# Will this change to a Trainium2 kernel pass its check?

The kernel runs 3 model parts in a row (f5, fnetb, gmlpl) on the 8 cores of one Trainium2 chip. It is written with Tile and Bass and kept as a source tree under src/, which a build step joins into one file. The check builds it, runs it in the instruction-level simulator with the race detector on, and compares the outputs with a reference. The source before the change passes.

## The change

~~~diff
--- a/src/f5/front.py
+++ b/src/f5/front.py
@@ -5,7 +5,7 @@
     consts.fill(nc, s)
     early.turn(nc, s, arena.bank16(0, early.n), consts, consts.ready)
     s.wait(nc.gpsimd, consts.filled)
-    first = FirstNorm(nc, arena, s, b, consts)
+    first = FirstNorm(nc, arena, s, b, consts, 0)
     norms = [first.tile(0)]
     silu = modulate.silu_cond(nc, s, b, early)
     norms.append(first.tile(1))
@@ -14,11 +14,11 @@
     modulate.part(nc, s, b, b.w_near, b.near_part, arena.bank(0, modulate.NEAR, at=384))
     first.scale(1, norms[1])
     rope.turn(nc, arena, s, b, consts, rope.spread(nc, s, b))
-    s.keep(b.w_near[:, :], b.silu[:, :], b.silu16[:, :], b.x.all()[0], b.stats[:, :, :, :], b.mv[:, :, :], b.rstd[:, :, :], b.nbias[:, :, :],
-           by="pe act dve pool")
+    s.keep(b.w_near[:, :], b.silu[:, :], b.silu16[:, :], b.x.all()[0], by="pe act dve pool")
+    first.keep("act dve pool")
     s.keep(b.cs[:, :, :, :], b.cos2[:, :, :], b.sin2[:, :, :], *arena.banks(0, 6), by="pe act dve pool")
 def run_rest(nc, arena, s, b, consts, cols):
-    first, norms = FirstNorm(nc, arena, s, b, consts), {}
+    first, norms = FirstNorm(nc, arena, s, b, consts, 2), {}
     for a in range(2, KT):
         norms[a] = first.tile(a)
         if a > 2:
@@ -26,11 +26,12 @@
     for a in range(4):
         first.turn(a)
     first.scale(KT - 1, norms[KT - 1])
-    first.turn(4)
+    far = modulate.part(nc, s, b, b.w_far, b.far_part, arena.bank(1, 48 - modulate.NEAR, at=384))
+    first.turn(4, {1: far})
     first.turn(5)
-    modulate.part(nc, s, b, b.w_far, b.far_part, arena.bank(1, 48 - modulate.NEAR, at=384))
     cols.turn(nc, s, arena.bank16(2, cols.n, at=768), consts)
     consts.fill_rest(nc, s)
-    s.keep(b.w_far[:, :], b.silu16[:, :], *b.x.all(), b.stats[:, :, :, :], b.mv[:, :, :], b.rstd[:, :, :], b.nbias[:, :, :], by="pe act dve pool")
+    s.keep(b.w_far[:, :], b.silu16[:, :], *b.x.all(), by="pe act dve pool")
+    first.keep("act dve pool")
     s.keep(*arena.banks(*range(8)), by="pe act dve")
 
--- a/src/f5/ln1.py
+++ b/src/f5/ln1.py
@@ -2,23 +2,26 @@
 from src.f5.config import EPS, KD, KT
 BY_DVE = (5,)
 class FirstNorm:
-    def __init__(self, nc, arena, s, b, consts):
+    def __init__(self, nc, arena, s, b, consts, base):
         self.nc, self.arena, self.s, self.b, self.consts = nc, arena, s, b, consts
-        self.ready = [None] * KT
+        self.ready, self.base, self.small = [None] * KT, base, b.small[base > 0]
     def tile(self, a):
-        nc, s, b = self.nc, self.s, self.b
-        norm = Norm(nc, s, EPS, b.stats[:, a, :, :], b.mv[:, a, :], b.rstd[:, a, :], self.consts.minus_half[:, :])
+        nc, s, b, n = self.nc, self.s, self.b, a - self.base
+        stats, mv, rstd, _ = self.small
+        norm = Norm(nc, s, EPS, stats[:, n, :, :], mv[:, n, :], rstd[:, n, :], self.consts.minus_half[:, :])
         for j in range(2):
             norm.part(j, b.x[a][:, j * 512 : (j + 1) * 512])
         norm.finish()
         return norm
     def scale(self, a, norm):
-        b = self.b
+        b, nbias = self.b, self.small[3][:, a - self.base, :]
         if a in BY_DVE:
             self.ready[a] = norm.by_dve(b.x[a], b.x[a])
         else:
-            norm.bias(b.nbias[:, a, :])
-            self.ready[a] = norm.by_act(b.x[a], b.x[a], b.nbias[:, a, :])
+            norm.bias(nbias)
+            self.ready[a] = norm.by_act(b.x[a], b.x[a], nbias)
+    def keep(self, by):
+        self.s.keep(*(t[(slice(None),) * len(t.shape)] for t in self.small), by=by)
     def turn(self, a, free={}):
         nc, s, b = self.nc, self.s, self.b
         s.wait(nc.tensor, self.ready[a])
--- a/src/f5/plan.py
+++ b/src/f5/plan.py
@@ -26,11 +26,13 @@
         lay(Region(*zones["f5"]), y0=([32, 8, 768], BF16))
         lay(Region(zones["fnet"][0] + 46 * 1024, 8 * 1024), y0_half=([64, 8, 384], BF16))
         lay(Region(*zones["front"]), y0_rest=([OWN, 8, 256], BF16))
-        lay(Region(zones["front"][0] + 47 * 1024, 2048), near=([128, 8, 16], F32), far=([128, 8, 32], F32))
+        lay(Region(zones["front"][0] + 47 * 1024, 2048), near=([128, 8, 16], F32), far=([128, 8, 32], F32),
+            stats_b=([128, 4, 2, 6], F32), mv_b=([128, 4, 2], F32), rstd_b=([128, 4, 1], F32), nbias_b=([128, 4, 1], F32))
         lay(Region(zones["fnet"][0] + 4096, 3072), cos2=([128, KT, 128], BF16), sin2=([128, KT, 128], BF16))
         lay(Region(*zones["f5"]), cs=([128, 2, KT, 32], BF16), cosT=([128, T], BF16), sinT=([128, T], BF16), near_part=([128, 16], F32), far_part=([128, 32], F32), _free=([128, 32], BF16),
             x_own=([OWN, D], BF16), gates=([OWN, 2, D], F32),
-            nbias=([128, KT, 1], F32), mod=([128, 48], F32), modT=([48, 128], F32),
-            silu=([128, 1], F32), silu16=([128, 1], BF16), stats=([128, KT, 2, 6], F32), mv=([128, KT, 2], F32),
-            rstd=([128, KT, 1], F32), negmax16=([128, 2 * KT], BF16), rsum=([128, 3, 1], F32))
+            nbias=([128, 2, 1], F32), mod=([128, 48], F32), modT=([48, 128], F32),
+            silu=([128, 1], F32), silu16=([128, 1], BF16), stats=([128, 2, 2, 6], F32), mv=([128, 2, 2], F32),
+            rstd=([128, 2, 1], F32), negmax16=([128, 2 * KT], BF16), rsum=([128, 3, 1], F32))
+        self.small = ((self.stats, self.mv, self.rstd, self.nbias), (self.stats_b, self.mv_b, self.rstd_b, self.nbias_b))
 
~~~

## Review

The diff moves the statistics tiles into a split set, self.small, and passes first.turn(4) a mapping {1: far}. This look reads src/f5/ln1.py around the hunk: how does turn use the mapping free?

~~~text
$ cat -n src/f5/ln1.py | sed -n '1,60p'
1	from src.common.norm import Norm
2	from src.f5.config import EPS, KD, KT
3	BY_DVE = (5,)
4	class FirstNorm:
5	    def __init__(self, nc, arena, s, b, consts):
6	        self.nc, self.arena, self.s, self.b, self.consts = nc, arena, s, b, consts
7	        self.ready = [None] * KT
8	    def tile(self, a):
9	        nc, s, b = self.nc, self.s, self.b
10	        norm = Norm(nc, s, EPS, b.stats[:, a, :, :], b.mv[:, a, :], b.rstd[:, a, :], self.consts.minus_half[:, :])
11	        for j in range(2):
12	            norm.part(j, b.x[a][:, j * 512 : (j + 1) * 512])
13	        norm.finish()
14	        return norm
15	    def scale(self, a, norm):
16	        b = self.b
17	        if a in BY_DVE:
18	            self.ready[a] = norm.by_dve(b.x[a], b.x[a])
19	        else:
20	            norm.bias(b.nbias[:, a, :])
21	            self.ready[a] = norm.by_act(b.x[a], b.x[a], b.nbias[:, a, :])
22	    def turn(self, a, free={}):
23	        nc, s, b = self.nc, self.s, self.b
24	        s.wait(nc.tensor, self.ready[a])
25	        for k in range(KD):
26	            s.wait(nc.tensor, free.get(k))
27	            out = self.arena.bank16(k, 128, at=a * 128)
28	            last = nc.tensor.transpose(out, b.x[a][:, k * 128 : (k + 1) * 128], self.consts.eye)
29	        return s.up("pe", last)
~~~

turn waits on the tensor engine for free.get(k) before transpose k into bank16(k, 128, at=a*128), so key 1 guards bank 1. The diff's modulate.part writes into arena.bank(1, 48 - NEAR, at=384). This look asks what modulate.part returns and which engines write and read that bank.

~~~text
$ cat -n src/f5/modulate.py | sed -n '1,60p'
1	from concourse import mybir
2	from src.f5.config import KD
3	ALU, ACTF, AX = mybir.AluOpType, mybir.ActivationFunctionType, mybir.AxisListType
4	NEAR = 2 * KD
5	def silu_cond(nc, s, b, cols):
6	    cond = cols.col("cond")
7	    s.wait(nc.scalar, cols.ready)
8	    s.wait(nc.vector, s.up("act", nc.scalar.activation(b.silu[:, :], cond, ACTF.Tanh, scale=0.5)))
9	    s.wait(nc.vector, s.up("dve", nc.vector.tensor_scalar(b.silu[:, :], b.silu[:, :], 1.0, 0.5, ALU.add, ALU.mult)))
10	    return s.up("dve", nc.vector.tensor_tensor(b.silu16[:, :], b.silu[:, :], cond, ALU.mult))
11	def part(nc, s, b, w, dst, out):
12	    for j in range(dst.shape[1]):
13	        last = nc.tensor.matmul(out[:, j : j + 1], w[:, j * 128 : (j + 1) * 128], b.silu16[:, :], start=True, stop=True)
14	    s.wait(nc.vector, s.up("pe", last))
15	    return s.up("dve", nc.vector.tensor_copy(dst[:, :], out), dst[:, :])
16	def total(nc, s, b, every, first, bias, scale):
17	    dst = b.mod[:, first : first + every.shape[2]]
18	    s.wait(nc.vector, s.up("dve", nc.vector.tensor_reduce(dst, every[:, :, :].rearrange("p r c -> p c r"), AX.X, ALU.add)))
19	    s.wait(nc.vector, s.up("dve", nc.vector.tensor_tensor(dst, dst, bias, ALU.add)))
20	    return s.up("dve", nc.vector.tensor_scalar_add(b.mod[:, scale : scale + KD], b.mod[:, scale : scale + KD], 1.0))
21	def turn_gates(nc, s, b, early, consts, out):
22	    s.wait(nc.tensor, total(nc, s, b, b.far, NEAR, early.col("b_mod", NEAR, 48 - NEAR), 32))
23	    s.wait(nc.vector, s.up("pe", nc.tensor.transpose(out, b.mod[:, :], consts.eye32)))
24	    s.up("dve", nc.vector.tensor_copy(b.modT[:, :], out), b.modT[:, :])
25	def gates(nc, b, scratch):
26	    nc.scalar.dma_start(out=scratch[:, :], in_=b.modT[:, :])
27	    for i, m in enumerate((2, 5)):
28	        row = scratch[8 * m : 8 * m + 8, :].rearrange("k p -> (k p)")
29	        nc.scalar.dma_start(out=b.gates[:, i, :], in_=row.partition_broadcast(b.gates.shape[0]))
~~~

modulate.part (lines 11-15) has the tensor engine write out, the vector engine copy it to dst, and it returns a dve mark, so far is that copy. Its lines 11-15 hold no s.wait on its w, dst or silu16. This look, from arena.bank in the diff, asks where bank, bank16 and banks place bytes.

~~~text
$ cat -n src/common/arena.py | sed -n '1,60p'
1	from concourse import mybir
2	F32, BF16 = mybir.dt.float32, mybir.dt.bfloat16
3	BANK = 512
4	def nbytes(shape, dtype):
5	    n = 4 if dtype == F32 else 2
6	    for s in shape[1:]:
7	        n *= s
8	    return (n + 31) // 32 * 32
9	class Region:
10	    def __init__(self, at, size):
11	        self.at, self.end, self.next = at, at + size, at
12	    def take(self, shape, dtype):
13	        at = self.next
14	        self.next += nbytes(shape, dtype)
15	        assert self.next <= self.end, f"region overflows by {self.next - self.end} bytes"
16	        return at
17	class Arena:
18	    def __init__(self, nc, size):
19	        self.nc = nc
20	        block = nc.alloc_sbuf_tensor("arena", [128, size], mybir.dt.uint8)
21	        self.base, self.size = nc.lookup_mloc(block).addr, size
22	        self.psum = [nc.alloc_psum_tensor(f"banks{i}", [128, 2 * BANK], F32) for i in range(4)]
23	    def place(self, name, at, shape, dtype=BF16):
24	        assert 0 <= at and at + nbytes(shape, dtype) <= self.size, (name, at)
25	        return self.nc.alloc_sbuf_tensor_at(name, list(shape), dtype, offset=self.base + at)
26	    def bank(self, b, cols=BANK, rows=128, at=0):
27	        at += (b % 2) * BANK
28	        return self.psum[b // 2][:rows, at : at + cols]
29	    def bank16(self, b, cols=2 * BANK, rows=128, at=0):
30	        at += (b % 2) * 2 * BANK
31	        return self.psum[b // 2][:, :].bitcast(BF16)[:rows, at : at + cols]
32	    def banks(self, *numbers):
33	        return [self.psum[i][:, :] for i in sorted({b // 2 for b in numbers})]
~~~

The memory side is unanswered: the diff places stats_b, mv_b, rstd_b and nbias_b beside near and far in a 2048-byte region of the front zone. This look, from the plan.py hunk, asks what else lies in the front zone and how lay and Region place tiles.

~~~text
$ cat -n src/f5/plan.py | sed -n '1,60p'
1	from src.common.arena import BF16, F32, Region
2	from src.common.pieces import Cols, Rows
3	from src.f5.config import D, E, FF, KD, KF, KT, OWN, T
4	class Buffers:
5	    def __init__(self, arena, zones):
6	        def lay(region, **tensors):
7	            for name, (shape, dtype) in tensors.items():
8	                setattr(self, name, arena.place("f5_" + name, region.take(shape, dtype), shape, dtype))
9	        def rest(region):
10	            return Region(region.next, region.end - region.next)
11	        region = Region(*zones["ffn"])
12	        self.w_up = Cols(arena, region, "f5_w_up", [128, KD, FF], 4)
13	        self.w_down = Rows(arena, region, "f5_w_down", [128, KF, D], 4)
14	        self.w_o = Rows(arena, Region(*zones["proj"]), "f5_w_o", [128, KD, D], 2)
15	        front = Region(*zones["front"])
16	        lay(front, wq=([128, KD, 128], BF16), wk=([128, KD, 128], BF16), wv=([128, KD, 128], BF16), hT=([128, KD, T], BF16))
17	        region = rest(front)
18	        self.x = Rows(arena, region, "f5_x", [128, KT, D], 3)
19	        lay(region, w_near=([128, 2 * D], BF16), w_far=([128, 4 * D], BF16))
20	        lay(rest(front), qraw=([128, T], BF16), kraw=([128, T], BF16), rot=([128, T], BF16), rot2=([128, T], BF16),
21	            q0=([128, T], BF16), q1=([128, T], BF16), k0=([128, T], BF16), k1=([128, T], BF16),
22	            v=([128, KT, 2, E + 1], BF16), pT=([128, 2, KT, T // 2], BF16),
23	            mix=([128, KT, 128], BF16), mixT=([128, T], BF16), mixR=([128, KD, OWN], BF16))
24	        lay(rest(front), hidT=([128, KF, OWN], BF16), y=([OWN, 768], BF16), y_rest=([OWN, 256], BF16))
25	        lay(Region(*zones["front"]), rows=([128, 2 * D], BF16), x1=([OWN, D], F32), xn1=([OWN, D], BF16), h2T=([128, KD, OWN], BF16))
26	        lay(Region(*zones["f5"]), y0=([32, 8, 768], BF16))
27	        lay(Region(zones["fnet"][0] + 46 * 1024, 8 * 1024), y0_half=([64, 8, 384], BF16))
28	        lay(Region(*zones["front"]), y0_rest=([OWN, 8, 256], BF16))
29	        lay(Region(zones["front"][0] + 47 * 1024, 2048), near=([128, 8, 16], F32), far=([128, 8, 32], F32))
30	        lay(Region(zones["fnet"][0] + 4096, 3072), cos2=([128, KT, 128], BF16), sin2=([128, KT, 128], BF16))
31	        lay(Region(*zones["f5"]), cs=([128, 2, KT, 32], BF16), cosT=([128, T], BF16), sinT=([128, T], BF16), near_part=([128, 16], F32), far_part=([128, 32], F32), _free=([128, 32], BF16),
32	            x_own=([OWN, D], BF16), gates=([OWN, 2, D], F32),
33	            nbias=([128, KT, 1], F32), mod=([128, 48], F32), modT=([48, 128], F32),
34	            silu=([128, 1], F32), silu16=([128, 1], BF16), stats=([128, KT, 2, 6], F32), mv=([128, KT, 2], F32),
35	            rstd=([128, KT, 1], F32), negmax16=([128, 2 * KT], BF16), rsum=([128, 3, 1], F32))
~~~

The bank question is answered: arena.py 26-31 places bank 1 at=384 at bytes 3584-3712 of psum[0] and turn(4) in bank 1 at 3072-3328, without overlap. The plan.py lines show near and far in the front zone, with other f5 tiles (lines 15-25 and 28), but not the tiles that other parts place there. This look, from the shrunk tiles and zones, asks who else uses those tiles and where the zones start.

~~~text
$ grep -rnE '\.stats|\.mv\b|\.rstd|\.nbias|\.small\b|FirstNorm|zones|Region\(|b\.far\b|b\.near\b|front\.run|run_rest|w_far' src
src/gmlpl/norm.py:6:    norm = Norm(nc, s, EPS, g.stats[0:ROWS, :, :], g.mv[0:ROWS, :], g.rstd[0:ROWS, :], consts.minus_half[0:ROWS, :])
src/gmlpl/norm.py:16:    s.keep(g.xcat[:, :], g.stats[:, :, :], g.mv[:, :], g.rstd[:, :], consts.minus_half[:, :], by="dve pool")
src/gmlpl/plan.py:4:    def __init__(self, arena, zones, behind):
src/gmlpl/plan.py:8:        lay(Region(behind, zones["ffn"][0] + zones["ffn"][1] - behind), w_v=([128, KD, MINE], BF16), w_u=([128, KD, MINE], BF16), w_out=([128, KF, D], BF16),
src/gmlpl/plan.py:11:        lay(Region(*zones["act"]), hT=([128, KD, T], BF16), v=([128, KT, MINE], BF16), vn=([128, KT, MINE], BF16), uT=([128, KF, T], BF16),
src/gmlpl/plan.py:13:        lay(Region(*zones["fnet"]), xcat=([128, D], BF16), xn=([ROWS, D], BF16), xall=([128, KT, D], BF16), recv0=([128, D], BF16), recv1=([128, D], BF16),
src/schedule.py:37:    stream.load([(b.w_near[:, :], w_mod[:, 0 : 2 * D]), x[2], (b.w_far[:, :], w_mod[:, 2 * D :])])
src/schedule.py:72:    const = Region(*ZONES["const"])
src/schedule.py:86:        with open_to(tc, b.near[:, :, :], b.far[:, :, :], sems=2) as cc:
src/schedule.py:88:                front.run(nc, arena, s, b, consts, early)
src/schedule.py:89:            gather_columns(cc, b.near, b.near_part)
src/schedule.py:91:                front.run_rest(nc, arena, s, b, consts, cols)
src/schedule.py:92:            gather_columns(cc, b.far, b.far_part, 1)
src/schedule.py:111:            s.keep(b.far[:, :, :], b.mod[:, :], early.cols[:, :], consts.raw[:, :], *arena.banks(6), by="pe dve")
src/common/norm.py:6:        self.parts, self.mv, self.rstd, self.minus_half = parts, mv, rstd, minus_half
src/common/norm.py:10:        nc, s, mv = self.nc, self.s, self.mv
src/common/norm.py:14:        self.ready = s.up("pool", nc.gpsimd.tensor_tensor(self.rstd, mv[:, 1:2], self.minus_half, ALU.pow))
src/common/norm.py:17:        ins = self.nc.vector.tensor_scalar(out, x, self.mv[:, 0:1], self.rstd, ALU.subtract, ALU.mult)
src/common/norm.py:21:        self.biased = self.s.up("dve", self.nc.vector.tensor_scalar(out, self.mv[:, 0:1], -1.0, self.rstd, ALU.mult, ALU.mult))
src/common/norm.py:24:        return self.s.up("act", self.nc.scalar.activation(out, x, ACTF.Identity, bias=bias, scale=self.rstd))
src/fnetb/norm1.py:6:    norm.bias(f.nbias[:, :])
src/fnetb/norm1.py:8:    scaled = (norm.by_dve(f.zn[:, lo], f.z[:, lo]), norm.by_act(f.zn[:, hi], f.z[:, hi], f.nbias[:, :]))
src/fnetb/layer.py:11:    norm = Norm(nc, s, EPS, f.stats[:, :, :], f.mv[:, :], f.rstd[:, :], consts.minus_half[:, :])
src/fnetb/layer.py:21:    s.keep(f.z[:, :], f.zn[:, :], f.res[:, :], f.stats[:, :, :], f.mv[:, :], f.rstd[:, :], f.nbias[:, :], f.ga[:, :], f.bab[:, :],
src/fnetb/norm2.py:7:    norm = Norm(nc, s, EPS, f.stats2[:, :, :], f.mv2[:, :], f.rstd2[:, :], consts.minus_half[:, :])
src/fnetb/norm2.py:18:        last = s.up("dve", nc.vector.scalar_tensor_tensor(out16[:, at], f.z[:, at], f.rstd2[:, :], f.bb[:, at], ALU.mult, ALU.add), *((out16,) if i == 0 else ()))
src/fnetb/norm2.py:21:    s.keep(f.recv[0][:, :], f.recv[1][:, :], f.stats2[:, :, :], f.mv2[:, :], f.rstd2[:, :], consts.minus_half[:, :], f.z[:, :], f.gb[:, :], f.bb[:, :], by="dve pool")
src/fnetb/norm2.py:24:    s.wait(nc.gpsimd, s.up("pool", nc.gpsimd.tensor_scalar(f.x2[:, :], f.z[:, :], f.rstd2[:, :], None, ALU.mult)))
src/fnetb/norm2.py:26:    s.keep(f.z[:, :], f.rstd2[:, :], f.bb[:, :], by="pool")
src/fnetb/plan.py:5:    def __init__(self, arena, zones):
src/fnetb/plan.py:9:        first, second = Region(*zones["fnet"]), Region(*zones["ffn"])
src/fnetb/plan.py:13:        lay(Region(zones["f5"][0], 4096), ct_rows=([128, 2, SLOTS * 128], BF16), ct_turn=([128, 2, SLOTS, 128], BF16))
src/fnetb/plan.py:14:        lay(Region(*zones["proj"]), rows=([128, 5 * D], BF16), ga=([128, D], BF16), gb=([128, D], BF16), bb=([128, D], BF16))
src/fnetb/plan.py:15:        lay(Region(*zones["act"]), x0=([128, SLOTS, HALF_D], BF16), mixp0=([128, HALF_D], BF16), mixp1=([128, HALF_D], BF16),
src/fnetb/plan.py:19:        lay(Region(*zones["front"]), _y0=([128, 2 * HALF_FF], BF16), x2=([128, D], F32), bab=([128, D], F32), _free=([128, D], F32),
src/fnetb/plan.py:21:        lay(Region(*zones["small"]), stats=([128, 2, 6], F32), mv=([128, 2], F32), rstd=([128, 1], F32), nbias=([128, 1], F32),
src/fnetb/plan.py:23:        self.ct = arena.place("fn_ct", zones["ct"][0], [128, SLOTS, 2, MINE], BF16)
src/f5/tail.py:6:    norm = Norm(nc, s, EPS, b.stats[0:OWN, 0, :, :], b.mv[0:OWN, 0, :], b.rstd[0:OWN, 0, :], consts.minus_half[0:OWN, :])
src/f5/tail.py:14:    s.keep(b.stats[:, :, :, :], b.mv[:, :, :], b.rstd[:, :, :], b.nbias[:, :, :], consts.minus_half[:, :], by="pe act dve pool")
src/f5/norm2.py:8:    norm.bias(b.nbias[0:OWN, 0, :])
(68 lines in all)
~~~

The grep shows tail.py 6 and norm2.py 8 using index 0 of the shrunk tiles, and schedule.py 86-92 opening b.near and b.far for gathers around front.run and run_rest; its list was cut, and zone starts were not shown. This look, from those schedule.py lines, asks what surrounds both front phases.

~~~text
$ cat -n src/schedule.py | sed -n '1,80p'
1	from concourse import bass, mybir
2	from src.common.arena import F32, Arena, Region
3	from src.common.columns import Columns
4	from src.common.consts import Consts
5	from src.common.exchange import gather_columns, gather_halves, open_to, scatter_columns, scatter_rows, share_tokens, stored_by_first, to_first, to_sibling
6	from src.common.section import Sections
7	from src.common.stream import Stream, chunks
8	from src.common.warm import Pulse, keep_warm
9	from src.f5 import attention, front, modulate, project, tail
10	from src.f5.config import BLOCK, D, WARM_MIX, WARM_MOD
11	from src.f5.plan import Buffers
12	from src.fnetb import layer as fnet
13	from src.fnetb import loads, norm2, tables, vectors
14	from src.fnetb.config import WARM_END as FN_WARM_END
15	from src.fnetb.config import WARM_MIX as FN_WARM_MIX
16	from src.fnetb.config import WARM_SHARE, WARM_SPREAD, WARM_STEP
17	from src.fnetb.plan import Buffers as FnetBuffers
18	from src.gmlpl import gate, total
19	from src.gmlpl import norm as gm_norm
20	from src.gmlpl import project as gm_project
21	from src.gmlpl import tables as gm_tables
22	from src.gmlpl.config import MINE, WARM_PARTS
23	from src.gmlpl.plan import Buffers as GmlpBuffers
24	ORDERED = (mybir.EngineType.PE, mybir.EngineType.Activation, mybir.EngineType.DVE, mybir.EngineType.Pool, mybir.EngineType.SP)
25	K = 1024
26	ZONES = dict(ffn=(0, 64 * K), fnet=(64 * K, 54 * K), proj=(118 * K, 16 * K), front=(134 * K, 49 * K), f5=(183 * K, 15 * K + 512), small=(198 * K + 512, 512), const=(199 * K, 5 * K), ct=(204 * K, 2 * K), act=(158 * K, 25 * K))
27	def first_loads(nc, stream, b, early, cols, consts, ins):
28	    x = [(dst, chunks(ins["f5_x"][256 * (2 - i) : 256 * (3 - i), :])) for i, dst in enumerate(b.x.all())]
29	    cs = [(b.cs[:, i, 2 * a : 2 * a + 2, :], chunks(ins["f5_" + n][256 * (2 - a) : 256 * (3 - a), :])) for i, n in enumerate(("cos", "sin")) for a in range(3)]
30	    names = [("b_q", "f5_b_q"), ("b_k", "f5_b_k"), ("b_v", "f5_b_v")] + [(f"{v}_a{i}", f"fnetb_{v}_a{i}") for i in (0, 1) for v in "gb"] + [("g_g", "gmlpl_g_a0"), ("g_b", "gmlpl_b_a0")]
31	    names += [("b_up", "f5_b_up"), ("b_up0", "fnetb_b_m0up"), ("b_up1", "fnetb_b_m1up")]
32	    stream.load([*consts.early(nc), x[0], x[1]])
33	    stream.together([early.load("cond", ins["f5_cond"][0, :]), early.load("b_mod", ins["f5_b_mod"])], nc.scalar)
34	    w_mod = ins["f5_w_mod"]
35	    stream.together(cs)
36	    stream.together([cols.load(name, ins[src]) for name, src in names], nc.scalar)
37	    stream.load([(b.w_near[:, :], w_mod[:, 0 : 2 * D]), x[2], (b.w_far[:, :], w_mod[:, 2 * D :])])
38	    stream.load([(dst[:, :, :], chunks(ins["f5_w_" + n])) for n, dst in (("q", b.wq), ("k", b.wk), ("v", b.wv))])
39	    stream.load(consts.late(nc))
40	def own_rows(b, ins, me):
41	    return [(b.x_own[BLOCK * i : BLOCK * (i + 1), :], ins["f5_x"][bass.ds(me * BLOCK + 256 * (2 - i), BLOCK), :]) for i in range(3)]
42	def crossed(recv, part):
43	    return [(recv[0:64, :], part[64:, :]), (recv[64:, :], part[0:64, :])]
44	def blocks_of(out, rows, n):
45	    return [(out[256 * (n - 1 - k) : 256 * (n - k), :].rearrange("(c i) d -> i c d", i=BLOCK), rows[BLOCK * k : BLOCK * (k + 1), :, :]) for k in range(n)]
46	def y0_moves(b):
47	    return [(lambda r: b.y0_half[:, r, :], b.y[0:64, 384:]), (lambda r: b.y0[:, r, :], b.y[64:, :]), (lambda r: b.y0_rest[:, r, :], b.y_rest[:, :])]
48	def y0_shared(out, x):
49	    late = out[256:, :].rearrange("(b j h i) d -> h b i j d", b=2, j=4, h=2)
50	    return [(late[h, 1 - n][:, :, 0:384], x[64 * h + 32 * n : 64 * h + 32 * n + 32, :, :]) for h in range(2) for n in range(2)]
51	def y0_sent(out, b):
52	    early = [(out[0:256, 0:768].rearrange("(c i) d -> i c d", i=BLOCK), b.y0[:, :, :])]
53	    return early + blocks_of(out[256:, 384:768], b.y0_half, 2) + blocks_of(out[:, 768:], b.y0_rest, 3)
54	def gmlp_loads(stream, g, own, ins, me):
55	    w = ins["gmlpl_w_in0"]
56	    for row in (g.bv, g.bpos, g.bout):
57	        stream.tc.nc.gpsimd.memset(row[:, :], 0.0)
58	    wp = ins["gmlpl_w_pos0"].rearrange("(c u q) t -> u c q t", c=8, u=2)
59	    bp = ins["gmlpl_b_pos0"].rearrange("(c u q) o -> o u c q", c=8, u=2)
60	    stream.together([(g.wp_rows[:, u, :], wp[u]) for u in range(2)])
61	    stream.load([(g.w_v[:, :, :], chunks(w[:, bass.ds(me * MINE + 3072, MINE)])), (g.w_u[:, :, :], chunks(w[:, bass.ds(me * MINE, MINE)]))])
62	    stream.load([(g.bv[0:1, :], ins["gmlpl_b_in0"][bass.ds(me * MINE + 3072, MINE)].unsqueeze(0))])
63	    stream.load([own.load("b_u", ins["gmlpl_b_in0"][bass.ds(me * MINE, MINE)])])
64	    stream.load([(dst[:, :], ins["gmlpl_" + n].partition_broadcast(128)) for n, dst in (("g_s0", g.gs), ("b_s0", g.bs))])
65	    stream.together([(g.bpos[0:1, u * 128 : (u + 1) * 128], bp[:, u]) for u in range(2)])
66	    stream.load([(g.w_out[:, :, :], chunks(ins["gmlpl_w_out0"])), (g.bout[0:1, :], ins["gmlpl_b_out0"].unsqueeze(0))])
67	def run(tc, ins, outs):
68	    nc = tc.nc
69	    ins = {k: v[(slice(None),) * len(v.shape)] for k, v in ins.items()}
70	    outs = [v[:, :] for v in outs]
71	    arena = Arena(nc, 206 * K)
72	    const = Region(*ZONES["const"])
73	    consts = Consts(arena, const)
74	    early = Columns(arena, const, "early", [("cond", 1), ("b_mod", 48)])
75	    parts = [("b_q", 1), ("b_k", 1), ("b_v", 1)] + [(f"{v}_a{i}", 6) for i in (0, 1) for v in "gb"]
76	    cols = Columns(arena, const, "vectors", parts + [("g_g", 8), ("g_b", 8), ("b_up", 16), ("b_up0", 12), ("b_up1", 12)])
77	    own = Columns(arena, const, "own", [("b_u", 3)])
78	    b = Buffers(arena, ZONES)
79	    f = FnetBuffers(arena, ZONES)
80	    g = GmlpBuffers(arena, ZONES, 36 * K)
~~~

Zones are now shown: front starts at 134K with 49K, and act overlaps it from 158K to 183K; the run sequence itself was past the printed lines. This look continues in schedule.py from line 80: what runs around front.run and run_rest?

~~~text
$ cat -n src/schedule.py | sed -n '81,135p'
81	    sections, stream = Sections(tc), Stream(tc)
82	    scratch = nc.dram_tensor("gate_rows", [48, 128], F32)
83	    weights = [loads.weights(f, ins, i) for i in range(2)]
84	    with tc.manual_schedule(engines=set(ORDERED)):
85	        first_loads(nc, stream, b, early, cols, consts, ins)
86	        with open_to(tc, b.near[:, :, :], b.far[:, :, :], sems=2) as cc:
87	            with sections.open("front", "pe act dve pool") as s:
88	                front.run(nc, arena, s, b, consts, early)
89	            gather_columns(cc, b.near, b.near_part)
90	            with sections.open("front", "pe act dve pool") as s:
91	                front.run_rest(nc, arena, s, b, consts, cols)
92	            gather_columns(cc, b.far, b.far_part, 1)
93	            keep_warm(nc, arena, sections, consts, 7, WARM_MOD, cols=128, at=384)
94	        with open_to(tc, b.mixR[:, :, :]) as cc:
95	            stream.hold()
96	            stream.load(b.w_o.loads(ins["f5_w_o"]) + b.w_up.loads(ins["f5_w_up"]) + b.w_down.loads(ins["f5_w_down"]))
97	            with sections.open("project", "pe act dve pool") as s:
98	                project.run(nc, arena, s, b, early, cols, consts, stream)
99	            nc.gpsimd.memset(b.rows[:, :], 0.0)
100	            stream.together([(b.rows[0:1, n * D : (n + 1) * D], ins[w].unsqueeze(0)) for n, w in enumerate(("f5_b_o", "f5_b_down"))])
101	            me = nc.sync.partition_id()
102	            stream.together(own_rows(b, ins, me))
103	            with sections.open("attention", "pe act dve pool") as s:
104	                attention.attend(nc, arena, b, consts, cols, s, project.late)
105	            stream.together(loads.token_tables(f, ins, me, 2 * (me // 2) + (me + 1) % 2))
106	            stream.hold()
107	            stream.load(weights[0])
108	            scatter_columns(cc, b.mixR, b.mixT)
109	        with sections.open("gates", "pe dve") as s:
110	            modulate.turn_gates(nc, s, b, early, consts, arena.bank(6, 128, rows=48))
111	            s.keep(b.far[:, :, :], b.mod[:, :], early.cols[:, :], consts.raw[:, :], *arena.banks(6), by="pe dve")
112	        modulate.gates(nc, b, scratch)
113	        with sections.open("permute", "pool") as s:
114	            tables.permute(nc, s, f)
115	        keep_warm(nc, arena, sections, consts, 4, WARM_MIX)
116	        with open_to(tc, f.x0[:, :, :], f.xp[64:, :], sems=3) as cc:
117	            with sections.open("tail", "pe act dve pool") as s:
118	                tail.run(nc, arena, s, b, consts, cols, stream)
119	            nc.gpsimd.memset(f.rows[:, :], 0.0)
120	            stream.together(vectors.load(f, ins, 0))
121	            with sections.open("vectors0", "pe act dve") as s:
122	                tables.turn(nc, arena, s, f, consts, 6)
123	                vectors.spread(nc, arena, s, f, consts)
124	            with sections.open("rest", "pe dve") as s:
125	                tail.rest(nc, arena, s, b, consts)
126	            to_sibling(tc, cc, [[(f.xp[64:, :], b.y[0:64, :])]])
127	            share_tokens(tc, cc, f.x0, b.y[0:64, :], 2, block=True)
128	        nc.vector.tensor_copy(f.xp[0:64, :], b.y[0:64, :])
129	        stream.together(vectors.load(f, ins, 1))
130	        stream.hold()
131	        stream.load(weights[1])
132	        for i in range(2):
133	            y0 = (b.y0[:, :, :], b.y0_rest[:, :, :], b.y0_half[:, :, :]) if i == 0 else ()
134	            with open_to(tc, *(r[:, :] for r in f.mixr), *y0, sems=5 if i == 0 else 3, tied=False) as cc:
135	                with sections.open(f"mixed{i}", "pe act dve") as s:
~~~

This look reads the Norm class that the diff's ln1.py imports, since mv, rstd and stats change tiles: does any of its methods count on shared state, and which engine writes and reads each statistics tile?

~~~text
$ cat -n src/common/norm.py | sed -n '1,40p'
1	from concourse import mybir
2	ALU, ACTF = mybir.AluOpType, mybir.ActivationFunctionType
3	class Norm:
4	    def __init__(self, nc, s, eps, parts, mv, rstd, minus_half):
5	        self.nc, self.s, self.eps = nc, s, eps
6	        self.parts, self.mv, self.rstd, self.minus_half = parts, mv, rstd, minus_half
7	    def part(self, j, x):
8	        self.last = self.s.up("dve", self.nc.vector.bn_stats(out=self.parts[:, j, :], in_=x))
9	    def finish(self):
10	        nc, s, mv = self.nc, self.s, self.mv
11	        s.wait(nc.vector, self.last)
12	        s.wait(nc.vector, s.up("dve", nc.vector.bn_aggr(out=mv[:, 0:2], in_=self.parts)))
13	        s.wait(nc.gpsimd, s.up("dve", nc.vector.tensor_scalar_add(mv[:, 1:2], mv[:, 1:2], self.eps)))
14	        self.ready = s.up("pool", nc.gpsimd.tensor_tensor(self.rstd, mv[:, 1:2], self.minus_half, ALU.pow))
15	    def by_dve(self, out, x, mark=True):
16	        self.s.wait(self.nc.vector, self.ready)
17	        ins = self.nc.vector.tensor_scalar(out, x, self.mv[:, 0:1], self.rstd, ALU.subtract, ALU.mult)
18	        return self.s.up("dve", ins)
19	    def bias(self, out):
20	        self.s.wait(self.nc.vector, self.ready)
21	        self.biased = self.s.up("dve", self.nc.vector.tensor_scalar(out, self.mv[:, 0:1], -1.0, self.rstd, ALU.mult, ALU.mult))
22	    def by_act(self, out, x, bias):
23	        self.s.wait(self.nc.scalar, self.biased)
24	        return self.s.up("act", self.nc.scalar.activation(out, x, ACTF.Identity, bias=bias, scale=self.rstd))
~~~

The schedule.py lines did not show the unchanged order in front.py around the diff's hunks. This look reads front.py whole: where do the turns stand relative to the moved modulate.part call?

~~~text
$ cat -n src/f5/front.py | sed -n '1,60p'
1	from src.f5 import modulate, rope
2	from src.f5.config import KT
3	from src.f5.ln1 import FirstNorm
4	def run(nc, arena, s, b, consts, early):
5	    consts.fill(nc, s)
6	    early.turn(nc, s, arena.bank16(0, early.n), consts, consts.ready)
7	    s.wait(nc.gpsimd, consts.filled)
8	    first = FirstNorm(nc, arena, s, b, consts)
9	    norms = [first.tile(0)]
10	    silu = modulate.silu_cond(nc, s, b, early)
11	    norms.append(first.tile(1))
12	    first.scale(0, norms[0])
13	    s.wait(nc.tensor, silu)
14	    modulate.part(nc, s, b, b.w_near, b.near_part, arena.bank(0, modulate.NEAR, at=384))
15	    first.scale(1, norms[1])
16	    rope.turn(nc, arena, s, b, consts, rope.spread(nc, s, b))
17	    s.keep(b.w_near[:, :], b.silu[:, :], b.silu16[:, :], b.x.all()[0], b.stats[:, :, :, :], b.mv[:, :, :], b.rstd[:, :, :], b.nbias[:, :, :],
18	           by="pe act dve pool")
19	    s.keep(b.cs[:, :, :, :], b.cos2[:, :, :], b.sin2[:, :, :], *arena.banks(0, 6), by="pe act dve pool")
20	def run_rest(nc, arena, s, b, consts, cols):
21	    first, norms = FirstNorm(nc, arena, s, b, consts), {}
22	    for a in range(2, KT):
23	        norms[a] = first.tile(a)
24	        if a > 2:
25	            first.scale(a - 1, norms[a - 1])
26	    for a in range(4):
27	        first.turn(a)
28	    first.scale(KT - 1, norms[KT - 1])
29	    first.turn(4)
30	    first.turn(5)
31	    modulate.part(nc, s, b, b.w_far, b.far_part, arena.bank(1, 48 - modulate.NEAR, at=384))
32	    cols.turn(nc, s, arena.bank16(2, cols.n, at=768), consts)
33	    consts.fill_rest(nc, s)
34	    s.keep(b.w_far[:, :], b.silu16[:, :], *b.x.all(), b.stats[:, :, :, :], b.mv[:, :, :], b.rstd[:, :, :], b.nbias[:, :, :], by="pe act dve pool")
35	    s.keep(*arena.banks(*range(8)), by="pe act dve")
~~~

norm.py shows vector and gpsimd writing statistics and scalar reading rstd and bias, with no shared state. front.py shows the two phases, which schedule.py 87-91 runs in separate sections, each with its own keep lists; the diff drops pe from keep for statistics. This look reads src/common/section.py, imported in schedule.py: what do keep and up do?

~~~text
$ cat -n src/common/section.py | sed -n '1,80p'
1	from contextlib import contextmanager
2	LINES = ("pe", "act", "dve", "pool", "dma")
3	class Section:
4	    def __init__(self, sems):
5	        self.sems, self.count, self.done, self.kept = sems, dict.fromkeys(sems, 0), {}, []
6	    def up(self, line, ins, *final):
7	        step = 16 if line == "dma" else 1
8	        self.count[line] += step
9	        ins.then_inc(self.sems[line], step)
10	        mark = (self.sems[line], self.count[line])
11	        if final:
12	            self.done.setdefault(mark, []).extend(final)
13	        return mark
14	    def wait(self, engine, *marks):
15	        for mark in marks:
16	            if mark is not None:
17	                engine.wait_ge(*mark)
18	    def at(self, mark, *tensors):
19	        self.done.setdefault(mark, []).extend(tensors)
20	    def keep(self, *tensors, by):
21	        self.kept.append((tensors, by))
22	    def close(self):
23	        for line, n in self.count.items():
24	            if n:
25	                self.done.setdefault((self.sems[line], n), [])
26	        for tensors, by in self.kept:
27	            for line in by.split():
28	                self.done[(self.sems[line], self.count[line])].extend(tensors)
29	class Sections:
30	    def __init__(self, tc):
31	        self.tc, self.turn = tc, dict.fromkeys(LINES, 0)
32	        self.sems = {line: [tc.alloc_semaphore(f"{line}_{i}") for i in range(2)] for line in LINES}
33	    @contextmanager
34	    def open(self, name, lines):
35	        sems = {}
36	        for line in lines.split():
37	            sems[line] = self.sems[line][self.turn[line] % 2]
38	            self.turn[line] += 1
39	        s = Section(sems)
40	        with self.tc.tile_critical(name=name, done=s.done):
41	            yield s
42	            s.close()
~~~

section.py shows keep adding tensors to the done map at each line's final count, and up marking tensors early; two semaphores per line alternate by section. What tile_critical does with done was not shown. This look, from section.py line 40, asks where lib/concourse defines tile_critical.

~~~text
$ grep -rnE 'tile_critical|done\b.*(sem|mark|tensor|critical)|critical.*(wait|clear|done)' lib/concourse
(library or docs, not printed)
~~~

The grep pointed to lib/concourse/tile_rust.pyi line 849 for tile_critical. This look follows it there: which engines wait at entry, and on which tensors?

~~~text
$ cat -n lib/concourse/tile_rust.pyi | sed -n '849,928p'
(library or docs, not printed)
~~~

The lines read in tile_rust.pyi give only the signature of tile_critical, so they did not show its entry waits; that point stays open.

## Verdict

1. The change gives each front section its own statistics tiles and moves the w_far matmuls ahead of turn(4).
2. Bytes: near (8*16*4=512) and far (8*32*4=1024) end at 1536; stats_b 192, mv_b 32, rstd_b 32, nbias_b 32 (arena.py 4-8) end at 1824, under 2048. w_far and near lie in front at other bytes (plan.py 16-29). The act zone (schedule.py 26) also covers these bytes; of its fnet tiles, line 116 opens x0, after both sections. The statistics tiles are kept by act, dve and pool, the engines in norm.py 7-24.
3. Index: base 2 with a from 2 to 5 gives 0 to 3. tail.py 6 and norm2.py 8 use index 0 of the old tiles.
4. Bank 1: far columns are bytes 3584-3712 of psum[0], turn(4) writes 3072-3328 and turn(5) 3328-3584. Formerly both turns preceded the matmuls; now free key 1 makes the tensor engine wait for the copy (ln1.py 26, modulate.py 14-15).
5. Cycle: the copy waits for matmuls standing before turn(4); on vector, scale(5) stands before the copy and waits for gpsimd's rstd. No cycle.
6. Heaviest risk: the sections no longer share statistics. They still share x.all()[0], silu16 and banks 0-1 (front.py 17-19, 34-35); semaphores alternate (section.py 37). Tile's entry waits were not shown, so this remains open, likely harmless.

Forecast: passes.

## The check

~~~text
tile_stack_f5_fnetb_gmlpl.py: 41 modules, 1424 lines
Relative error of output 0 in the simulator: 2.490e-03
Relative error of output 1 in the simulator: 4.624e-03
Relative error of output 2 in the simulator: 6.190e-03
1 passed
~~~

## What the pass rests on

The changed kernel passes the check, as forecast; the entry waits of tile_critical remain unseen. The wait keyed 1 in first.turn(4, {1: far}) covers different bytes of one bank, by ln1.py 26 and arena.py 26-31. Does a page in docs say whether a tensor-engine write and a vector read may share a PSUM bank?

~~~text
$ grep -rnE 'same (PSUM )?bank|bank.{0,40}(race|collision|conflict|fatal|while)|PSUM.{0,60}(collision|conflict|race)' docs
(library or docs, not printed)
~~~

The point also concerns the simulator itself, because the docs may be silent on what the check enforces. This look asks in lib/concourse whether a rule on accesses to one PSUM bank by two engines is stated, and in which file and lines.

~~~text
$ grep -rnE 'same (PSUM )?bank|[Bb]ank.{0,30}(RaceCondition|[Cc]ollision|granular)|(RaceCondition|[Rr]ace detector).{0,60}(bank|PSUM)' lib/concourse
(library or docs, not printed)
~~~

Yes: docs/trainium-docs/memories/02-psum.md lines 11 and 183-189 say a tensor-engine write and a vector read at the same time in one bank and one 32-partition quadrant collide and are not arbitrated. The other search pointed to lib/concourse/race_detector.pyi line 44, a PsumBankConflict class. Does its description require an order even for disjoint bytes of a bank?

~~~text
$ cat -n lib/concourse/race_detector.pyi | sed -n '20,75p'
(library or docs, not printed)
~~~

Yes: PsumBankConflict in race_detector.pyi lines 44-49 applies to unordered accesses of one bank by two engines within one quadrant, with byte overlap irrelevant. The safety of the moved modulate.part rests on the wait for the far mark. Does the run report this class when the mark is taken from turn(4)?

In src/f5/front.py the mapping {1: far} makes the tensor engine wait, before its transpose into bank 1 (src/f5/ln1.py line 26), for the vector engine's copy of the w_far sums out of that bank. The bytes are disjoint, 3584-3712 against 3072-3328 of psum[0], but the bank is one. Without the wait nothing in the printed lines orders that copy with the transposes of turn(4) and turn(5) in bank 1, so the race detector should raise PsumBankConflict between the vector engine's read and a tensor engine write.

~~~diff
--- a/src/f5/front.py
+++ b/src/f5/front.py
@@ -27,7 +27,7 @@
         first.turn(a)
     first.scale(KT - 1, norms[KT - 1])
     far = modulate.part(nc, s, b, b.w_far, b.far_part, arena.bank(1, 48 - modulate.NEAR, at=384))
-    first.turn(4, {1: far})
+    first.turn(4)
     first.turn(5)
     cols.turn(nc, s, arena.bank16(2, cols.n, at=768), consts)
     consts.fill_rest(nc, s)
~~~

The build should succeed; the simulator run should stop in the race detector with PsumBankConflict, likely naming the vector engine's copy in src/f5/modulate.py line 15 and a transpose from src/f5/ln1.py line 31 in bank 1.

~~~text
tile_stack_f5_fnetb_gmlpl.py: 41 modules, 1424 lines
E   concourse.bass_interp.WorkerRaceCondition: Worker process crashed during simulation: 1 (exit code 1), 2 (exit code 1), 3 (exit code 1), 4 (exit code 1), 5 (exit code 1), 6 (exit code 1), 7 (exit code 1), 8 (exit code 1)
E   Worker 1 raised bass_rust.PsumBankConflict: PSUM bank conflict (core 0): PE WRITE(banks0) and the earlier DVE READ(banks0) both use PSUM bank 1, partitions 0-31, and nothing orders them: the earlier instruction is DVE instruction #36 and engine PE is only synchronized with DVE instructions through #34. Two engines may not access one 2048-byte PSUM bank within the same 32-partition quadrant at the same time, reads included and whether or not their bytes overlap (here partitions 0-127 on DVE and 0-127 on PE): the bank is one single-ported RAM per partition and the hardware does not arbitrate. On trn2 the NEFF runs to completion and NRT reports TRAINIUM_NC_ERROR_TYPE_PSUM_COLLISION (NRT_EXEC_COMPLETED_WITH_ERR, code 1004), a colliding read can return corrupted data and a colliding Activation or DVE write is mostly dropped; measured for every pairing of a PE write, an Activation read or write and a DVE read or write in one block, clean across quadrants and across banks. Order the two with a semaphore wait, or put them on different banks. (neuron-cc's scheduler fences such pairs, in a
E   Prior Instruction I-541 : DVE TensorCopy wait:S[pe_0]>=4 out=[dt.float32@timed_kernel/f5_far_part_161_set:[[32, 128], [1, 32]]] in=[dt.float32@banks0_set+896:[[1024, 128], [1, 32]]]  update:S[dve_1]++1 layer=timed_kernel
E   Current Instruction I-544 :  PE Matmult out=[dt.bfloat16@banks0_set+1536:[[2048, 128], [1, 128]]] in=[dt.bfloat16@timed_kernel/tables_96_set:[[400, 128], [1, 128]], dt.bfloat16@timed_kernel/f5_x_2_123_set+128:[[2048, 128], [1, 128]]] start_tensor_calc=True stop_tensor_calc=True is_transpose=True tile_size=(128, 128) tile_position=(0, 0)  layer=timed_kernel
E   Prior READ AP: PhysicalAccessPattern(ap=[[1024, 128], [1, 32]], offset=896, dtype=dt.float32, dynamic_ap_info=None, memref='banks0', memsetref='banks0_set', shape_register=None, bass_ap=None)
E   Current WRITE AP: PhysicalAccessPattern(ap=[[2048, 128], [1, 128]], offset=1536, dtype=dt.bfloat16, dynamic_ap_info=None, memref='banks0', memsetref='banks0_set', shape_register=None, bass_ap=None)
E   Prior Instruction Traceback:
E     File "test_sim_stack_f5_fnetb_gmlpl.py", line 1161, in test_tile_stack_f5_fnetb_gmlpl
E       _rtest()
E     File "test_sim_stack_f5_fnetb_gmlpl.py", line 867, in test_tile_stack_f5_fnetb_gmlpl
E       _ret = tile_stack_f5_fnetb_gmlpl_kernel(tc, ins, outs)
E     File "src/main.py:16, in tile_stack_f5_fnetb_gmlpl_kernel
E       schedule__run(tc, ins, outs)
E     File "src/schedule.py:91, in schedule__run
E       f5_front__run_rest(nc, arena, s, b, consts, cols)
E     File "src/f5/front.py:29, in f5_front__run_rest
E       far = f5_modulate__part(nc, s, b, b.w_far, b.far_part, arena.bank(1, 48 - f5_modulate__NEAR, at=384))
E     File "src/f5/modulate.py:15, in f5_modulate__part
E       return s.up("dve", nc.vector.tensor_copy(dst[:, :], out), dst[:, :])
E   Current Instruction Traceback:
E     File "test_sim_stack_f5_fnetb_gmlpl.py", line 1161, in test_tile_stack_f5_fnetb_gmlpl
E       _rtest()
E     File "test_sim_stack_f5_fnetb_gmlpl.py", line 867, in test_tile_stack_f5_fnetb_gmlpl
E       _ret = tile_stack_f5_fnetb_gmlpl_kernel(tc, ins, outs)
E     File "src/main.py:16, in tile_stack_f5_fnetb_gmlpl_kernel
E       schedule__run(tc, ins, outs)
E     File "src/schedule.py:91, in schedule__run
E       f5_front__run_rest(nc, arena, s, b, consts, cols)
E     File "src/f5/front.py:30, in f5_front__run_rest
E       first.turn(4)
E     File "src/f5/ln1.py:31, in turn
E       last = nc.tensor.transpose(out, b.x[a][:, k * 128 : (k + 1) * 128], self.consts.eye)
E   (The other workers' errors are in this exception's `raised`, and on stderr.)
1 failed
~~~

## Why

In src/f5/front.py, run_rest now places the w_far matmuls before turn(4), so the vector engine's copy of their sums can meet that turn's transpose in bank 1. The copy reads bytes 3584-3712 of psum[0] and the transpose writes 3072-3328: different bytes, one bank. The mapping {1: far} makes the tensor engine wait for the copy before this transpose. With that mark the check passed; with only the mark removed, worker 1 raised PsumBankConflict between the copy (modulate.py:15) and the transpose (ln1.py:31). The runs do not isolate the split statistics tiles or their keep lists. To carry away: for the w_far copy and turn(4)'s transpose in bank 1, the transpose before the matmuls held, the transpose after the copy by the far mark held, and the version with neither order failed.

Read before the verdict: src/f5/ln1.py:1-60, src/f5/modulate.py:1-60, src/common/arena.py:1-60, src/f5/plan.py:1-60, src/schedule.py:1-80, src/schedule.py:81-135, src/common/norm.py:1-40, src/f5/front.py:1-60, src/common/section.py:1-80, lib/concourse/tile_rust.pyi:849-928.
